# Will this change to a Trainium2 kernel pass its check?

The kernel runs 3 model parts in a row (switch, bloom560, glmedge) on the 8 cores of one Trainium2 chip. It is written with Tile and Bass and kept as a source tree under src/, which a build step joins into one file. The check builds it, runs it in the instruction-level simulator with the race detector on, and compares the outputs with a reference. The source before the change passes.

## The change

~~~diff
--- a/src/bloom560/mlp.py
+++ b/src/bloom560/mlp.py
@@ -2,22 +2,24 @@
 from src.bloom560.outproj import HALVES, row_bias
 from src.common.columns import turned
 from src.common.kernel import ACTF
+BANKS = (6, 2, 7, 3, 4, 5)
 def up(k, ready):
     nc, a, pe, act, s = k.nc, k.a, k.pe, k.act, k.nc.scalar
     ticks = []
     for g in range(FT // 4):
-        bank = a.bank(3 + g % 4)
-        if g >= 4:
-            act.wait(nc.tensor, ticks[g - 4])
-        for m in range(4 * g, 4 * g + 4):
-            for t in range(KT):
-                if g == 0:
-                    ready[t][0].wait(nc.tensor, ready[t][1])
-                w = getattr(a, f"wu2_{t}")
-                last = nc.tensor.matmul(bank[:, 128 * (m % 4) : 128 * (m % 4) + 128], w[:, 512 * g + m % 4 : 512 * g + 512 : 4], a.h3t[:, t, :], start=t == 0, stop=t == KT - 1)
+        if g >= 3:
+            act.wait(nc.tensor, ticks[max(0, g - 6)])
+        bank = a.bank(BANKS[g % 6])
+        out = [bank[:, 128 * m : 128 * m + 128] if g else a.bank(3 + m)[:, 0:128] for m in range(4)]
+        steps = [(m, t) for m in range(4) for t in range(KT)]
+        for m, t in steps if g else sorted(steps, key=lambda x: x[1]):
+            if g == 0:
+                ready[t][0].wait(nc.tensor, ready[t][1])
+            w = getattr(a, f"wu2_{t}")
+            last = nc.tensor.matmul(out[m], w[:, 512 * g + m : 512 * g + 512 : 4], a.h3t[:, t, :], start=t == 0, stop=t == KT - 1)
         pe.wait(s, pe(last))
         for m in range(4 * g, 4 * g + 4):
-            last = s.activation(a.hid2[:, m, :], bank[:, 128 * (m % 4) : 128 * (m % 4) + 128], ACTF.Gelu_apprx_tanh, bias=turned(a, "bloom560_b_up", 8 * (m % 4) + g))
+            last = s.activation(a.hid2[:, m, :], out[m % 4], ACTF.Gelu_apprx_tanh, bias=turned(a, "bloom560_b_up", 8 * (m % 4) + g))
         ticks.append(act(last))
     return ticks
 def down(k, ticks, late):
--- a/src/bloom560/sections.py
+++ b/src/bloom560/sections.py
@@ -17,6 +17,7 @@
     ):
         touch(k, pe="comb", act="z2t", dve="y0b z2")
         k.act.wait(k.nc.scalar, k.act(k.nc.scalar.activation(k.a.y0b[:, 767:768], k.a.zeros[:, 0:1], ACTF.Copy)))
+        warm(k, 4, 8)
         front.norm(k, *combine.combine(k))
         finished(k, k.dve, "z2t")
 def attend(k):
@@ -29,6 +30,7 @@
     ):
         glm_front.constants(k)
         touch(k, pe="wqkv2", act="qa2 vt2 v2 p2", dve="k2 qb2 s2 mix2")
+        warm(k, 3, 3)
         biases = prepare.biases(k)
         warm(k, 3, 14)
         rest(k, "z2t")
--- a/src/switch/sections.py
+++ b/src/switch/sections.py
@@ -41,6 +41,7 @@
             if i % 2:
                 x.turn(i // 2)
         gain = columns.copy_sixes(k, a.bank(1), sixes)
+        warm(k, 3, 5)
         got_b = load.load_bias(k)
         load.load_out_projection(k)
         load.load_own_tokens(k)
@@ -95,7 +96,7 @@
         route.sender(k)
         outproj.begin(k)
         touch(k, pe="wo1", act="sent", dve="h1", bank=6, spare=5)
-        warm(k, 6, 2)
+        warm(k, 6, 6)
         outproj.select(k, outproj.project(k))
         finished(k, k.act, "sent")
         finished(k, k.dve, "sent")
~~~

## Review

The diff rewrites up() in src/bloom560/mlp.py: PSUM banks now come from BANKS = (6, 2, 7, 3, 4, 5), and group 0 writes banks 3 to 6 at once. This look reads the whole of the unchanged file, to find which banks down() uses and which waits stand around group 0.

~~~text
$ cat -n src/bloom560/mlp.py | sed -n '1,70p'
1	from src.bloom560.config import FT, KT
2	from src.bloom560.outproj import HALVES, row_bias
3	from src.common.columns import turned
4	from src.common.kernel import ACTF
5	def up(k, ready):
6	    nc, a, pe, act, s = k.nc, k.a, k.pe, k.act, k.nc.scalar
7	    ticks = []
8	    for g in range(FT // 4):
9	        bank = a.bank(3 + g % 4)
10	        if g >= 4:
11	            act.wait(nc.tensor, ticks[g - 4])
12	        for m in range(4 * g, 4 * g + 4):
13	            for t in range(KT):
14	                if g == 0:
15	                    ready[t][0].wait(nc.tensor, ready[t][1])
16	                w = getattr(a, f"wu2_{t}")
17	                last = nc.tensor.matmul(bank[:, 128 * (m % 4) : 128 * (m % 4) + 128], w[:, 512 * g + m % 4 : 512 * g + 512 : 4], a.h3t[:, t, :], start=t == 0, stop=t == KT - 1)
18	        pe.wait(s, pe(last))
19	        for m in range(4 * g, 4 * g + 4):
20	            last = s.activation(a.hid2[:, m, :], bank[:, 128 * (m % 4) : 128 * (m % 4) + 128], ACTF.Gelu_apprx_tanh, bias=turned(a, "bloom560_b_up", 8 * (m % 4) + g))
21	        ticks.append(act(last))
22	    return ticks
23	def down(k, ticks, late):
24	    nc, a = k.nc, k.a
25	    done = []
26	    for lo, hi in HALVES:
27	        row_bias(k, 1, lo)
28	        for m in range(FT):
29	            k.act.wait(nc.tensor, ticks[m // 4])
30	            if lo == 0 and m % 4 == 0 and m // 4 in late:
31	                nc.tensor.wait_ge(*late[m // 4])
32	            w = getattr(a, f"wd2_{m // 4}")
33	            last = nc.tensor.matmul(a.ps[:, lo:hi], a.hid2[:, m, :], w[:, m % 4, lo:hi], start=False, stop=m == FT - 1, skip_group_check=True)
34	        done.append(k.pe(last))
35	    return done
~~~

The file shows up() on banks 3 to 6 before the change and down() accumulating into a.ps[:, lo:hi] after row_bias; the callers and the extra banks' users were not shown. Since the diff adds banks 2 and 7 and several warm calls, this look asks where bank() and warm are defined and used in src.

~~~text
$ grep -rnE 'def bank|bank\([0-9a-z]|def warm|warm\(|bank=' src
src/bloom560/sections.py:33:        warm(k, 3, 14)
src/bloom560/sections.py:53:        warm(k, 2, 4)
src/bloom560/sections.py:72:        warm(k, 3, 10)
src/bloom560/mlp.py:9:        bank = a.bank(3 + g % 4)
src/bloom560/front.py:7:    warm(k, 4, 8)
src/bloom560/front.py:25:        zt = a.bank(2 + i, dtype=BF)[:, 0:384]
src/bloom560/outproj.py:25:    warm(k, 3, 8)
src/bloom560/outproj.py:42:        zt = a.bank(bank, dtype=BF).rearrange("p (i t) -> p i t", t=128)
src/bloom560/prepare.py:38:    pe.wait(v, pe(columns.turn(k, a.bank(7))))
src/bloom560/prepare.py:39:    cols = dve(v.tensor_copy(a.cols[:], a.bank(7).bitcast(BF)[:, 0 : columns.NT]))
src/bloom560/prepare.py:43:        out = a.bank(7)[:, m : m + 1]
src/bloom560/prepare.py:51:    dve.wait(v, dve(v.tensor_tensor(a.bias2[:, 0:3], a.bank(7)[:, 0:3], a.cols[:, at : at + 3], op=ALU.add)))
src/bloom560/qkv.py:13:        bank, z = a.bank(self.banks[m]), self.z.rearrange("p r k (b j) -> p k b r j", b=2)
src/bloom560/qkv.py:20:        cols, bank, head_a, head_b = slice(512 * c, 512 * c + 512), a.bank(self.banks[m]), slice(0, 64), slice(64, 128)
src/bloom560/qkv.py:37:        vt = a.bank(self.banks[TURNED], dtype=BF)[:, 0:512]
src/switch/experts.py:9:        outs = {t: a.bank(bank)[:, 256 * (t % 2) : 256 * (t % 2) + SLOTS] for t in tiles}
src/switch/experts.py:49:        first, second = a.bank(low)[:, 0 : hi - lo], a.bank(high)[:, 0 : hi - lo]
src/switch/experts.py:70:            out = a.bank(banks[h])[:, (hi - lo) * h * (lo > 0) : (hi - lo) * (h * (lo > 0) + 1)]
src/switch/experts.py:78:            k.act(nc.scalar.copy(a.back[:, :, lo:hi], a.bank(3).rearrange("p (h f) -> p h f", h=2)))
src/switch/fallback.py:9:    turned = a.bank(2, dtype=BF)[:, 0:768]
src/switch/fallback.py:16:    nc, a, ins, out = k.nc, k.a, k.ins, k.a.bank(3)
src/switch/sections.py:23:        warm(k, 3, 12)
src/switch/sections.py:38:        sixes = columns.turn_sixes(k, a.bank(1))
src/switch/sections.py:43:        gain = columns.copy_sixes(k, a.bank(1), sixes)
src/switch/sections.py:97:        touch(k, pe="wo1", act="sent", dve="h1", bank=6, spare=5)
src/switch/sections.py:98:        warm(k, 6, 2)
src/switch/sections.py:103:        rows = columns.turn_rest(k, a.bank(7)[:, 420:])
src/switch/sections.py:104:        warm(k, 6, 6)
src/switch/sections.py:107:        columns.copy_rest(k, a.bank(7)[:, 420:], rows)
src/switch/sections.py:118:        warm(k, 6, 2)
src/switch/route.py:11:    nc, a, v, dve, ps = k.nc, k.a, k.nc.vector, k.dve, k.a.bank(7)
src/switch/route.py:12:    warm(k, 6, 1)
src/switch/route.py:22:    nc, a, v, dve, pe, ps = k.nc, k.a, k.nc.vector, k.dve, k.pe, k.a.bank(7)
src/switch/route.py:23:    warm(k, 6, 3)
src/switch/route.py:68:    bank = a.bank(7, dtype=BF)
src/switch/outproj.py:31:    warm(k, 6, 6)
src/switch/qkv.py:28:    nc, out, in_ = k.nc, tiles(k.a.k1[:, 512 * n : 512 * n + 512]), natural(k.a.bank(2 + n))
src/switch/qkv.py:33:    nc, out, in_ = k.nc, tiles(k.a.qf1[:, 512 * n : 512 * n + 512], back=True), natural(k.a.bank(6 + n))
src/common/warm.py:2:def warm(k, bank, n):
src/common/warm.py:3:    out = k.a.bank(bank) if isinstance(bank, int) else bank
(60 lines in all)
~~~

The grep shows warm in src/common/warm.py, and uses of bank 2 in front.py and bank 7 in prepare.py; the definition of bank was not in the lines. From the hunks of src/bloom560/sections.py, this look asks what scope each warm call falls in, and what runs right before up().

~~~text
$ cat -n src/bloom560/sections.py | sed -n '1,80p'
1	from src.bloom560 import attention, front, load, mlp, outproj, prepare
2	from src.common.kernel import ACTF
3	from src.common.norm import LN_EXP
4	from src.common.order import finished, section
5	from src.common.stream import rest
6	from src.common.warm import touch, warm
7	from src.glmedge import front as glm_front
8	from src.glmedge import load as glm_load
9	from src.glmedge import mlp as glm_mlp
10	from src.switch import combine
11	def begin(k):
12	    with section(
13	        k, "bloom_norm",
14	        pe="ps comb back_in ident z2 zeros",
15	        act="ps zeros y0b mv2 z2t",
16	        dve="ps y0b st2 mv2 z2",
17	    ):
18	        touch(k, pe="comb", act="z2t", dve="y0b z2")
19	        k.act.wait(k.nc.scalar, k.act(k.nc.scalar.activation(k.a.y0b[:, 767:768], k.a.zeros[:, 0:1], ACTF.Copy)))
20	        front.norm(k, *combine.combine(k))
21	        finished(k, k.dve, "z2t")
22	def attend(k):
23	    with section(
24	        k, "bloom_attention",
25	        pe="ps ident vrows vquads wraw2 ba2 wext2 bx2 wqkv2 zall2_0 zall2_1 vt2 qa2 qb2 k2 p2 pt2 v2 nat2 zeros",
26	        act="ps zeros bias2 qa2 vt2 v2 s2 negm2 p2 pt2 mix2",
27	        dve="ps cols bias2 qa2 qb2 k2 v2 alibi2 negm2 s2 pt2 rec2 nat2 mix2",
28	        pool="strip3",
29	    ):
30	        glm_front.constants(k)
31	        touch(k, pe="wqkv2", act="qa2 vt2 v2 p2", dve="k2 qb2 s2 mix2")
32	        biases = prepare.biases(k)
33	        warm(k, 3, 14)
34	        rest(k, "z2t")
35	        load.load_up(k, (6,))
36	        k.dve.wait(k.nc.sync, biases)
37	        load.load_up(k, (2, 7))
38	        load.load_row_biases(k)
39	        load.load_down(k, range(4))
40	        attention.attention(k, biases)
41	def feed(k):
42	    nc = k.nc
43	    with section(
44	        k, "bloom_mlp",
45	        pe="ps zeros ones brow2 ident y0b got2 wo2 z3 h3t hid2 y1b " + " ".join(f"wd2_{i}" for i in range(8)),
46	        act="ps zeros mv2 shift2 z3 h3t hid2 cols r3 gate3",
47	        dve="w3u colv",
48	    ):
49	        touch(k, pe="wo2 wu2_0 wu2_3 wu2_6 wu2_2 wu2_7 wd2_0 wd2_1", act="hid2", dve="z3 h3t")
50	        rest(k, "mix2")
51	        late = load.load_down(k, range(4, 8))
52	        outproj.begin(k)
53	        warm(k, 2, 4)
54	        ticks = outproj.project(k)
55	        k.pe.wait(nc.sync, ticks[-1])
56	        loaded = glm_load.load_gate_up(k)
57	        ready = outproj.norm(k, ticks)
58	        glm_front.own_rows(k)
59	        finished(k, k.dve, "own3")
60	        gelu = mlp.up(k, ready)
61	        finished(k, k.pe, *(f"wu2_{i}" for i in range(8)))
62	        k.pe.wait(nc.sync, k.pe.n)
63	        glm_load.load_down(k)
64	        nc.scalar.preload_act_table_set(LN_EXP)
65	        fold = glm_mlp.Fold(k, loaded)
66	        fold.multiply("gate")
67	        finished(k, k.act, "w3g")
68	        fold.multiply("up")
69	        finished(k, k.act, "w3u")
70	        fold.add("gate", range(8))
71	        done = mlp.down(k, gelu, late)
72	        warm(k, 3, 10)
73	        glm_front.scale(k, glm_front.round_rows(k, done, lambda: fold.add("up", range(4))))
74	        finished(k, k.dve, *"ps st2 mv2 shift2 z3 h3t junk3 r3 strip3 w3g z4".split())
75	        fold.add("up", range(4, 8))
~~~

The same grep left the bodies of touch and the bank accessor unseen, and bank()'s definition was not among the 40 lines printed of 60. From the path src/common/warm.py that it printed, this look asks what src/common/warm.py holds in full: which bytes warm writes, which operands it reads, and whether any semaphore is waited on or raised.

~~~text
$ grep -rnE . src/common/warm.py
1:from src.common.kernel import ACTF
2:def warm(k, bank, n):
3:    out = k.a.bank(bank) if isinstance(bank, int) else bank
4:    for _ in range(n):
5:        k.nc.tensor.matmul(out, k.a.zeros[:, 0:128], k.a.zeros[:], start=True, stop=True)
6:def touch(k, pe="", act="", dve="", bank=7, spare=6):
7:    nc, column = k.nc, k.a.first_column
8:    for name in pe.split():
9:        nc.tensor.matmul(k.a.bank(bank)[0:1, 0:1], column(name), k.a.zeros[:, 0:1], start=True, stop=True)
10:    for names, eng, c, row in ((act, nc.scalar, k.act, 0), (dve, nc.vector, k.dve, 32)):
11:        cells = [column(name) for name in names.split()] + [k.a.bank(spare)[row : row + 1, 0:1]]
12:        for cell in cells:
13:            rows = slice(0, 128) if cell.shape[0] == 128 else slice(row, row + 1)
14:            last = eng.activation(cell, k.a.zeros[rows, 0:1], ACTF.Copy) if eng is nc.scalar else eng.memset(cell, 0.0)
15:        c.wait(eng, c(last))
16:    return k.dve.n
~~~

warm() writes a whole bank from zeros, and section bloom_mlp runs outproj.project, outproj.norm, own_rows and up, then Fold and down. Since those functions may share the new banks 2 and 7, this look asks, starting from the Fold named at sections.py line 65, which PSUM regions src/glmedge/mlp.py names and what it waits on.

~~~text
$ grep -rnE . src/glmedge/mlp.py
1:from src.common.arena import BF
2:from src.common.columns import eight
3:from src.common.kernel import ACTF, ALU
4:from src.common.order import finished
5:from src.common.stream import landed
6:from src.glmedge.config import FT, KT
7:BANKS = (0, 1, 2, 7)
8:class Fold:
9:    def __init__(self, k, loaded):
10:        self.k, self.loaded, self.ticks = k, loaded, {}
11:    def multiply(self, name):
12:        k, s = self.k, self.k.nc.scalar
13:        landed(s, self.loaded[name][0])
14:        w = k.a.w3g if name == "gate" else k.a.w3u
15:        self.ticks[name] = [k.act(s.activation(w[:, 0, t, :], w[:, 0, t, :], ACTF.Copy, scale=eight(k.a, "glmedge_g_m", t))) for t in range(KT)]
16:    def add(self, name, tiles):
17:        k, v = self.k, self.k.nc.vector
18:        if 0 in tiles:
19:            landed(v, self.loaded[name][1])
20:        w = k.a.w3g if name == "gate" else k.a.w3u
21:        for t in tiles:
22:            k.act.wait(v, self.ticks[name][t])
23:            last = v.scalar_tensor_tensor(w[:, 0, t, :], w[:, 1, t, :], eight(k.a, "glmedge_g_m", t, 1), w[:, 0, t, :], op0=ALU.mult, op1=ALU.add)
24:        k.dve(last)
25:def turn(k):
26:    nc, a, act = k.nc, k.a, k.act
27:    ticks = []
28:    for half, bank in enumerate((5, 6)):
29:        out = a.bank(bank, dtype=BF)[:, 0:512]
30:        for t in range(4):
31:            last = nc.tensor.transpose(out[:, 128 * t : 128 * t + 128], a.x4n[:, 4 * half + t :: KT], a.ident[:])
32:        k.pe.wait(nc.scalar, k.pe(last))
33:        ticks.append(act(nc.scalar.copy(a.x4[:, 4 * half : 4 * half + 4, :], out.rearrange("p (k r) -> p k r", k=4))))
34:    return ticks
35:def gate_up(k, turned, touched):
36:    nc, a, pe, v, s, dve, act = k.nc, k.a, k.pe, k.nc.vector, k.nc.scalar, k.dve, k.act
37:    hid = a.hid3[:].rearrange("p m t -> p (m t)")
38:    ticks = []
39:    for i, w in enumerate((a.w3g, a.w3u)):
40:        for first, n in ((0, 4), (4, 2)):
(82 lines in all)
~~~

The lines show that Fold.multiply and Fold.add work on w3g and w3u with no PSUM write, so they do not compete for banks 2 and 7. Project and norm run before up(), with own_rows between norm and up(): this look asks which banks src/bloom560/outproj.py, imported at mlp.py line 2, writes and reads, and which waits the ready entries stand for.

~~~text
$ cat -n src/bloom560/outproj.py | sed -n '1,75p'
1	from src.bloom560.config import EPS, KT
2	from src.common.arena import BF
3	from src.common.columns import eight
4	from src.common.kernel import ACTF, ALU
5	from src.common.warm import warm
6	HALVES = ((0, 512), (512, 1024))
7	def row_bias(k, i, lo, start=False):
8	    return k.nc.tensor.matmul(k.a.ps[:, lo : lo + 512], k.a.ones[0:1, :], k.a.brow2[0:1, i, lo : lo + 512], start=start, stop=False, skip_group_check=True)
9	def begin(k):
10	    nc, a = k.nc, k.a
11	    for lo, _ in HALVES:
12	        row_bias(k, 0, lo, start=True)
13	    for lo, hi, at in ((0, 512, 0), (512, 768, 512), (768, 1024, 0)):
14	        nc.tensor.matmul(a.ps[:, lo:hi], a.ident[:], a.y0b[:, at : at + hi - lo], start=False, stop=False, skip_group_check=True)
15	def project(k):
16	    nc, a = k.nc, k.a
17	    ticks = []
18	    for lo, hi in HALVES:
19	        for r in range(8):
20	            last = nc.tensor.matmul(a.ps[:, lo:hi], a.got2[:, r, :], a.wo2[:, r, lo:hi], start=False, stop=r == 7, skip_group_check=True)
21	        ticks.append(k.pe(last))
22	    return ticks
23	def norm(k, ticks):
24	    nc, a, pe, v, s, dve, act = k.nc, k.a, k.pe, k.nc.vector, k.nc.scalar, k.dve, k.act
25	    warm(k, 3, 8)
26	    for i, (lo, hi) in enumerate(HALVES):
27	        pe.wait(v, ticks[i])
28	        last = v.bn_stats(out=a.st2[:, i, :], in_=a.ps[:, lo:hi])
29	    dve.wait(v, dve(last))
30	    dve.wait(s, dve(v.bn_aggr(out=a.mv2[:], in_=a.st2[:, 0:2, :])))
31	    act.wait(s, act(s.activation(a.mv2[:, 1:2], a.mv2[:, 1:2], ACTF.Ln, bias=EPS)))
32	    rstd = act(s.activation(a.mv2[:, 1:2], a.mv2[:, 1:2], ACTF.Exp, scale=-0.5))
33	    act.wait(v, rstd)
34	    shift = dve(v.scalar_tensor_tensor(a.shift2[:], a.mv2[:, 0:1], -1.0, a.mv2[:, 1:2], op0=ALU.mult, op1=ALU.mult))
35	    first = dve(v.tensor_scalar(a.z3[:, 0:512], a.ps[:, 0:512], a.mv2[:, 0:1], a.mv2[:, 1:2], op0=ALU.subtract, op1=ALU.mult))
36	    dve.wait(s, shift)
37	    second = act(s.activation(a.z3[:, 512:1024], a.ps[:, 512:1024], ACTF.Identity, bias=a.shift2[:], scale=a.mv2[:, 1:2]))
38	    dve.wait(nc.tensor, first)
39	    act.wait(nc.tensor, second)
40	    ready = {}
41	    for tiles, bank, eng in (((0, 2, 3, 5, 6), 2, v), ((1, 4, 7), 7, s)):
42	        zt = a.bank(bank, dtype=BF).rearrange("p (i t) -> p i t", t=128)
43	        for i, t in enumerate(tiles):
44	            last = nc.tensor.transpose(zt[:, i, :], a.z3[:, t::KT], a.ident[:])
45	        pe.wait(eng, pe(last))
46	        for i, t in enumerate(tiles):
47	            out, g, b = a.h3t[:, t, :], eight(a, "bloom560_g_m", t), eight(a, "bloom560_b_m", t)
48	            if eng is s:
49	                ready[t] = act, act(s.activation(out, zt[:, i, :], ACTF.Identity, bias=b, scale=g))
50	            else:
51	                ready[t] = dve, dve(v.tensor_scalar(out, zt[:, i, :], g, b, op0=ALU.mult, op1=ALU.add))
52	    return ready
~~~

Banks 2 and 7 hold the z3 transposes, and every reader of them in norm yields a ready entry that up() makes the tensor engine await in group 0. The banks own_rows uses were not shown. Next hunk: in src/switch/sections.py, does bank 3 hold live data when warm(k, 3, 5) follows copy_sixes?

~~~text
$ cat -n src/switch/sections.py | sed -n '9,88p'
9	from src.switch import attention, experts, front, load, outproj, qkv, route
10	def attend(k):
11	    nc, a = k.nc, k.a
12	    with section(
13	        k, "switch_attention",
14	        pe="ps ident zeros six x1all h1t w_raw qa1 qb1 k1 p1 pt1 v1 nat1 flip",
15	        act="ps x1all junk_s r1 colv h1t qf1 k1 v1 s1 negm1 p1 pt1 mix1",
16	        dve="ps counti row16 colv x1all junk_v r1 h1t side k1 qf1 qa1 qb1 bias_a bias_b s1 negm1 pt1 rec1 nat1 mix1",
17	        pool=constants.ALL + " w_raw six wext2 v1 mix1",
18	    ):
19	        got_s = columns.load_sixes(k)
20	        nc.scalar.preload_act_table_set(LN_EXP)
21	        first = constants.begin(k)
22	        k.pool.wait(nc.tensor, first)
23	        warm(k, 3, 12)
24	        got_i = k.load_index()
25	        got_x = front.load_x(k, 0, 2) | front.load_x(k, 2, 2)
26	        got_w = qkv.load_w(k, qkv.K)
27	        got_x |= front.load_x(k, 4, 4)
28	        got_w |= qkv.load_w(k, qkv.Q, qkv.V)
29	        k.pid, k.pid_sp = k.find(nc.vector, got_i), k.find(nc.sync, got_i)
30	        k.half, k.half_s, k.half_sp = k.pid % 2, k.find(nc.scalar, got_i) % 2, k.pid_sp % 2
31	        got_w = qkv.own_first(k, got_w, k.find(nc.gpsimd, got_i) % 2)
32	        x = front.Tokens(k, got_x)
33	        for i in range(4):
34	            x.square(i)
35	            if i % 2:
36	                x.rstd(i // 2)
37	        nc.tensor.wait_ge(*got_s)
38	        sixes = columns.turn_sixes(k, a.bank(1))
39	        for i in range(4):
40	            x.scale(i)
41	            if i % 2:
42	                x.turn(i // 2)
43	        gain = columns.copy_sixes(k, a.bank(1), sixes)
44	        got_b = load.load_bias(k)
45	        load.load_out_projection(k)
46	        load.load_own_tokens(k)
47	        route.load_gates(k)
48	        load.load_expert(k, "gate")
49	        columns.load_rest(k)
50	        load.load_expert(k, "up")
51	        for engine in (nc.scalar, nc.vector):
52	            k.dve.wait(engine, gain)
53	        for b in (1, 0, 2):
54	            x.out(0, b)
55	        k.pool.wait(nc.tensor, got_w[qkv.K])
56	        first_k = qkv.project(k, qkv.K, 0, x)
57	        k.pool.wait(nc.tensor, got_w[qkv.Q])
58	        first_q = qkv.project(k, qkv.Q, 0, x)
59	        for i in range(4, 8):
60	            x.square(i)
61	        x.rstd(2)
62	        x.rstd(3)
63	        for i in range(4, 8):
64	            x.scale(i)
65	            if i % 2:
66	                x.turn(i // 2)
67	        k.dve.wait(nc.gpsimd, k.dve.n)
68	        ones = k.pool(nc.gpsimd.memset(a.v1[:, :, :, 64:65], 1.0))
69	        late = constants.build(k)
70	        zeros = k.pool(nc.gpsimd.memset(a.mix1[:], 0.0))
71	        bloom_load.load_qkv(k, prepare.zero(k))
72	        keys = [qkv.keys(k, 0, first_k, on_act=True)]
73	        queries = qkv.queries(k, 0, first_q, on_act=True)
74	        for b in range(3):
75	            x.out(1, b)
76	        second_k = qkv.project(k, qkv.K, 1, x)
77	        k.pool.wait(nc.vector, first)
78	        own = qkv.own(k, 0, queries)
79	        keys.append(qkv.keys(k, 1, second_k, on_act=True))
80	        for ticket in got_b:
81	            nc.vector.wait_ge(*ticket)
82	        k.pool.wait(nc.tensor, got_w[qkv.V])
83	        attention.Attention(k, x, ones, {0: [*keys, (k.dve, own)]}, (late, zeros)).run()
84	def dispatch(k):
85	    a = k.a
86	    with section(
87	        k, "switch_dispatch",
88	        pe="ps ident selg compact xo got1 wo1 sel h1 zeros below mown owner mine ones split blocks nrowb six eight sloperow",
~~~

Those lines stop before line 98. They show x.turn(0) and x.turn(1) at line 42 ahead of the new warm(k, 3, 5), while x.out(0, b) at line 54 follows it, so turned data may sit in PSUM then. This look asks which PSUM bytes Tokens of src/switch/front.py, named at line 32, writes in turn and reads in out.

~~~text
$ grep -rnE 'bank|ps\[|PS|def |turned|transpose|wait|offset|out\(|zt|h1t|return|BF|F32|for |self\.' src/switch/front.py
1:from src.common.arena import BF
5:from src.switch.config import D, EPS, KT
8:def load_x(k, first, n):
11:    return dict.fromkeys(range(first, first + n), k.stream.load(k.a.x1all, k.a.x1all[:, first : first + n, :], x[:, i : i + n, :]))
13:    def __init__(self, k, got):
14:        self.k, self.got, self.ticks, self.squared = k, got, {}, {}
15:    def wait(self, engine, *key):
16:        counter, tick = self.ticks[key]
17:        counter.wait(engine, tick)
18:    def square(self, i):
19:        nc, a = self.k.nc, self.k.a
20:        eng, c, junk = (nc.scalar, self.k.act, a.junk_s) if i in ON_ACT else (nc.vector, self.k.dve, a.junk_v)
21:        eng.wait_ge(*self.got[i])
22:        if eng in self.squared:
23:            c.wait(eng, self.squared[eng])
24:        self.squared[eng] = c(mean_square(nc, eng, junk[:], a.x1all[:, i, :], D, a.r1[:, i : i + 1]))
25:        self.ticks["square", i] = c, self.squared[eng]
26:    def rstd(self, j):
27:        a, s, act = self.k.a, self.k.nc.scalar, self.k.act
29:        for i in (2 * j, 2 * j + 1):
30:            self.wait(s, "square", i)
31:        act.wait(s, act(s.activation(r, r, ACTF.Ln, bias=EPS)))
32:        self.ticks["rstd", j] = act, act(s.activation(r, r, ACTF.Exp, scale=-0.5))
33:    def scale(self, i):
34:        x, v = self.k.a.x1all[:, i, :], self.k.nc.vector
35:        self.wait(v, "rstd", i // 2)
36:        self.ticks["scale", i] = self.k.dve, self.k.dve(v.tensor_scalar_mul(x, x, self.k.a.r1[:, i : i + 1]))
37:    def turn(self, j):
38:        a, nc, n = self.k.a, self.k.nc, j // 2
39:        for i in (2 * j, 2 * j + 1):
40:            self.wait(nc.tensor, "scale", i)
41:        for c in range(KT):
43:                self.wait(nc.tensor, "out", 0, c | 1)
44:            for i in (2 * j, 2 * j + 1):
46:                last = nc.tensor.transpose(a.bank(TURNED[c // 2], dtype=BF)[:, at : at + 128], a.x1all[:, i, c::KT], a.ident[:])
48:                self.ticks["turned", n, c // 2] = self.k.pe, self.k.pe(last)
49:    def out(self, n, b):
50:        a, nc = self.k.a, self.k.nc
51:        eng, counter = (nc.scalar, self.k.act) if b == 1 else (nc.vector, self.k.dve)
52:        self.wait(eng, "turned", n, b)
(43 lines in all)
~~~

turn() transposes into a.bank(TURNED[c // 2]) and out() waits on those transposes from the scalar or vector engine, so a turned bank stays live until out reads it. The value of TURNED, at an unprinted line of src/switch/front.py, decides the matter: this look asks what it holds and which bank out(0, b) reads.

~~~text
$ cat -n src/switch/front.py | sed -n '1,62p'
1	from src.common.arena import BF
2	from src.common.columns import six
3	from src.common.kernel import ACTF
4	from src.common.norm import mean_square
5	from src.switch.config import D, EPS, KT
6	TURNED = (0, 4, 5)
7	ON_ACT = (1, 3, 4, 5)
8	def load_x(k, first, n):
9	    half, i = first // 4, first % 4
10	    x = k.ins["switch_x"][512 * half : 512 * half + 512, :].rearrange("(p i) f -> p i f", i=4)
11	    return dict.fromkeys(range(first, first + n), k.stream.load(k.a.x1all, k.a.x1all[:, first : first + n, :], x[:, i : i + n, :]))
12	class Tokens:
13	    def __init__(self, k, got):
14	        self.k, self.got, self.ticks, self.squared = k, got, {}, {}
15	    def wait(self, engine, *key):
16	        counter, tick = self.ticks[key]
17	        counter.wait(engine, tick)
18	    def square(self, i):
19	        nc, a = self.k.nc, self.k.a
20	        eng, c, junk = (nc.scalar, self.k.act, a.junk_s) if i in ON_ACT else (nc.vector, self.k.dve, a.junk_v)
21	        eng.wait_ge(*self.got[i])
22	        if eng in self.squared:
23	            c.wait(eng, self.squared[eng])
24	        self.squared[eng] = c(mean_square(nc, eng, junk[:], a.x1all[:, i, :], D, a.r1[:, i : i + 1]))
25	        self.ticks["square", i] = c, self.squared[eng]
26	    def rstd(self, j):
27	        a, s, act = self.k.a, self.k.nc.scalar, self.k.act
28	        r = a.r1[:, 2 * j : 2 * j + 2]
29	        for i in (2 * j, 2 * j + 1):
30	            self.wait(s, "square", i)
31	        act.wait(s, act(s.activation(r, r, ACTF.Ln, bias=EPS)))
32	        self.ticks["rstd", j] = act, act(s.activation(r, r, ACTF.Exp, scale=-0.5))
33	    def scale(self, i):
34	        x, v = self.k.a.x1all[:, i, :], self.k.nc.vector
35	        self.wait(v, "rstd", i // 2)
36	        self.ticks["scale", i] = self.k.dve, self.k.dve(v.tensor_scalar_mul(x, x, self.k.a.r1[:, i : i + 1]))
37	    def turn(self, j):
38	        a, nc, n = self.k.a, self.k.nc, j // 2
39	        for i in (2 * j, 2 * j + 1):
40	            self.wait(nc.tensor, "scale", i)
41	        for c in range(KT):
42	            if j == 2:
43	                self.wait(nc.tensor, "out", 0, c | 1)
44	            for i in (2 * j, 2 * j + 1):
45	                at = 512 * (c % 2) + 128 * (i % 4)
46	                last = nc.tensor.transpose(a.bank(TURNED[c // 2], dtype=BF)[:, at : at + 128], a.x1all[:, i, c::KT], a.ident[:])
47	            if j % 2 and c % 2:
48	                self.ticks["turned", n, c // 2] = self.k.pe, self.k.pe(last)
49	    def out(self, n, b):
50	        a, nc = self.k.a, self.k.nc
51	        eng, counter = (nc.scalar, self.k.act) if b == 1 else (nc.vector, self.k.dve)
52	        self.wait(eng, "turned", n, b)
53	        for c in (2 * b, 2 * b + 1):
54	            out, in_, g = a.h1t[:, c, 512 * n : 512 * n + 512], a.bank(TURNED[b], dtype=BF)[:, 512 * (c % 2) :][:, 0:512], six(a, "switch_g_a", c)
55	            self.ticks["out", n, c] = counter, counter(eng.activation(out, in_, ACTF.Copy, scale=g) if b == 1 else eng.tensor_scalar_mul(out, in_, g))
~~~

TURNED is (0, 4, 5), so turn and out leave bank 3 alone at the new switch warm. Both bloom warms instead follow touch at the head of a section, where the earlier section's PSUM readers may linger. This look asks what section and finished, imported from src/common/order.py at sections.py line 4, do to order ps between sections.

~~~text
$ cat -n src/common/order.py | sed -n '1,70p'
1	from contextlib import contextmanager
2	class Counter:
3	    def __init__(self, tc, name, engine):
4	        self.sem, self.engine, self.n = tc.alloc_semaphore(name), engine, 0
5	        self.seen = {}
6	    def __call__(self, ins, by=1):
7	        ins.then_inc(self.sem, by)
8	        self.n += by
9	        return self.n
10	    def wait(self, engine, tick):
11	        if tick > self.seen.get(engine, 0):
12	            engine.wait_ge(self.sem, tick)
13	            self.seen[engine] = tick
14	    def reset(self):
15	        self.n, self.seen = 0, {}
16	def finished(k, counter, *names):
17	    k.early.setdefault((counter.sem, counter.n), []).extend(getattr(k.a, x)[:] for x in names)
18	@contextmanager
19	def section(k, name, **uses):
20	    counters = dict(pe=k.pe, act=k.act, dve=k.dve, pool=k.pool)
21	    for c in counters.values():
22	        c.reset()
23	    k.stream.reset()
24	    k.early, done = {}, {}
25	    with k.tc.tile_critical(name=name, done=done):
26	        yield
27	        for which, names in uses.items():
28	            c = counters[which]
29	            assert c.n, (name, which)
30	            done.setdefault((c.sem, c.n), []).extend(getattr(k.a, x)[:] for x in names.split())
31	        for key, tensors in (*k.early.items(), *k.stream.done.items()):
32	            done.setdefault(key, []).extend(tensors)
~~~

Order.py shows that section wraps tile_critical and hands the whole tensor k.a.ps[:] over with the counters' final values, so cross-section order rests on ps spanning the banks. From line 2 of outproj.py, which imports BF from src/common/arena.py, this look asks how bank() maps onto ps and what first_column returns.

~~~text
$ cat -n src/common/arena.py | sed -n '1,64p'
1	from concourse import mybir
2	BF, F32, I32 = mybir.dt.bfloat16, mybir.dt.float32, mybir.dt.int32
3	SIZE = {BF: 2, F32: 4, I32: 4}
4	BYTES = 210_944
5	W0 = 0
6	WD2, WU2, WO2, WQ2 = 0, 65_536, 131_072, 147_456
7	A0 = 158_208
8	C0 = 206_848
9	def nbytes(free, dtype):
10	    n = SIZE[dtype]
11	    for x in free:
12	        n *= x
13	    return n
14	class Arena:
15	    def __init__(self, tc, *plans):
16	        nc = tc.nc
17	        nc.alloc_sbuf_tensor("arena", [128, BYTES], mybir.dt.uint8)
18	        base = nc.sbuf_base - BYTES
19	        self.plan = {}
20	        for plan in plans:
21	            for name, (offset, free, dtype) in plan.items():
22	                assert name not in self.plan and offset % 32 == 0 and offset + nbytes(free, dtype) <= BYTES, name
23	                self.plan[name] = (offset, free, dtype)
24	                setattr(self, name, nc.alloc_sbuf_tensor_at(name, [128, *free], dtype, offset=base + offset))
25	        self.ps = nc.alloc_psum_tensor("ps", [128, 4096], F32)
26	    def first_column(self, name):
27	        column = getattr(self, name)[:]
28	        while len(column.shape) > 2:
29	            column = column[:, 0]
30	        return column[:, 0:1]
31	    def bank(self, b, n=1, dtype=F32):
32	        view = self.ps[:, 512 * b : 512 * (b + n)]
33	        return view if dtype == F32 else view.bitcast(dtype)
34	def stack(base, *items, end=BYTES):
35	    plan, at = {}, base
36	    for name, free, dtype in items:
37	        plan[name] = (at, free, dtype)
38	        at += -(-nbytes(free, dtype) // 32) * 32
39	    assert at <= end, (items[-1][0], at, end)
40	    return plan
~~~

bank(b) is columns 512b to 512b+511 of the one tensor ps, so each bank is separate and each lies inside what section hands over. Still open is own_rows, at sections.py line 58, between norm and up(). This look asks whether src/glmedge/front.py writes or reads banks 2 to 7 there.

~~~text
$ grep -rnE . src/glmedge/front.py
1:import concourse.bass as bass
2:from src.common.kernel import ACTF, ALU
3:from src.common.order import finished
4:from src.common.norm import mean_square
5:from src.bloom560.outproj import HALVES
6:from src.glmedge.config import EPS, R
7:def constants(k):
8:    a, g, pool = k.a, k.nc.gpsimd, k.pool
9:    pool.wait(g, pool(g.memset(a.strip3[:], 0.0)))
10:    pool(g.affine_select(out=a.strip3[:], in_=a.strip3[:], pattern=[[-2, 240]], compare_op=ALU.not_equal, fill=1.0, base=223, channel_multiplier=1))
11:def own_rows(k):
12:    return k.dve(k.nc.vector.tensor_copy(k.a.own3[:], k.a.strip3[:, bass.ds(112 - k.pid * 16, 128)]))
13:def round_rows(k, done, beside):
14:    nc, a, pe, v, s, dve, act = k.nc, k.a, k.pe, k.nc.vector, k.nc.scalar, k.dve, k.act
15:    (lo, mid), (_, hi) = HALVES
16:    pe.wait(v, done[0])
17:    one = dve(v.tensor_copy(a.y1b[:, lo:mid], a.ps[:, lo:mid]))
18:    finished(k, dve, "y1b")
19:    dve.wait(v, one)
20:    dve.wait(v, dve(mean_square(nc, v, a.junk3[:], a.y1b[:, lo:mid], R, a.r3[:, 0:1])))
21:    first = dve(v.tensor_scalar(a.r3[:, 0:1], a.r3[:, 0:1], EPS, None, op0=ALU.add))
22:    beside()
23:    pe.wait(s, done[1])
24:    squared = act(mean_square(nc, s, a.gate3[:, 0:512], a.ps[:, mid:hi], R, a.r3[:, 1:2]))
25:    act.wait(v, squared)
26:    two = dve(v.tensor_copy(a.y1b[:, mid:hi], a.ps[:, mid:hi]))
27:    finished(k, dve, "y1b")
28:    act.wait(s, squared)
29:    dve.wait(s, first)
30:    act.wait(s, act(s.activation(a.r3[:, 1:2], a.r3[:, 1:2], ACTF.Ln, bias=a.r3[:, 0:1])))
31:    rstd = act(s.activation(a.r3[:, 0:1], a.r3[:, 1:2], ACTF.Exp, scale=-0.5))
32:    dve.wait(v, two)
33:    return rstd
34:def scale(k, rstd):
35:    k.act.wait(k.nc.vector, rstd)
36:    k.dve(k.nc.vector.tensor_scalar_mul(k.a.z4[0:32, :], k.a.y1b[0:32, :], k.a.r3[0:32, 0:1]))
~~~

The answer is no: own_rows is one vector copy of strip3 to own3, with no PSUM access, so nothing read uses banks 2 to 7 between norm and up(). Left open: how tile_critical places section-entry waits, and bank 4 and bank 3 use in combine, prepare and line 95 onward.

## Verdict

1. The change gives up() six banks instead of four, makes group 0 run t-major over banks 3 to 6, and adds warm matmuls. 2. Banks 2 and 7 hold the z3 transposes (outproj.py 41-51). Each reader yields a ready entry; group 0 awaits every ready[t] before group 1 writes bank 2, so this is closed. 3. Bank 6 takes touch's spare cells (warm.py 11-15). Group 0 follows the waits at outproj.py 38-39 on later vector and scalar ticks: closed. 4. Reuse: groups 3, 4, 5 and 6 take banks 3, 4, 5 and 6, read by group 0, and wait for ticks[0]; a group 7 takes bank 2 and waits for ticks[1]: closed. 5. Interleaved accumulation opens one region per bank, and arena.py 31-33 makes banks disjoint, so no start flag meets another pending sum. 6. own_rows and Fold touch no PSUM; down() accumulates in columns 0 to 1023, banks 0 and 1: closed. 7. Switch warm(k, 3, 5): turned tokens lie in banks 0, 4 and 5, sixes in bank 1: closed on the lines read. 8. Most weight: warms on banks 4 and 3 at section heads run after touch writes ps. order.py 20-32 hands over all of ps, which likely makes touch wait for earlier readers; tile_critical was not read, so this stays open. The warm at line 98 changes only its count, and its surroundings were not read. Likely outcome: passes.

Forecast: passes.

## The check

~~~text
tile_stack_switch_bloom560_glmedge.py: 40 modules, 1779 lines
Relative error of output 0 in the simulator: 4.142e-03
Relative error of output 1 in the simulator: 6.884e-03
Relative error of output 2 in the simulator: 8.045e-03
1 passed
~~~

## What the pass rests on

The check passed, with relative errors of 4.142e-03, 6.884e-03 and 8.045e-03. A pass leaves open which order matters most; point 4 of the verdict points at the act wait on ticks[max(0, g - 6)]. This look asks how the changed mlp.py writes that guard, and whether another wait on the scalar engine stands between group 0 and group 3 on the tensor engine.

~~~text
$ cat -n src/bloom560/mlp.py | sed -n '1,40p'
1	from src.bloom560.config import FT, KT
2	from src.bloom560.outproj import HALVES, row_bias
3	from src.common.columns import turned
4	from src.common.kernel import ACTF
5	BANKS = (6, 2, 7, 3, 4, 5)
6	def up(k, ready):
7	    nc, a, pe, act, s = k.nc, k.a, k.pe, k.act, k.nc.scalar
8	    ticks = []
9	    for g in range(FT // 4):
10	        if g >= 3:
11	            act.wait(nc.tensor, ticks[max(0, g - 6)])
12	        bank = a.bank(BANKS[g % 6])
13	        out = [bank[:, 128 * m : 128 * m + 128] if g else a.bank(3 + m)[:, 0:128] for m in range(4)]
14	        steps = [(m, t) for m in range(4) for t in range(KT)]
15	        for m, t in steps if g else sorted(steps, key=lambda x: x[1]):
16	            if g == 0:
17	                ready[t][0].wait(nc.tensor, ready[t][1])
18	            w = getattr(a, f"wu2_{t}")
19	            last = nc.tensor.matmul(out[m], w[:, 512 * g + m : 512 * g + 512 : 4], a.h3t[:, t, :], start=t == 0, stop=t == KT - 1)
20	        pe.wait(s, pe(last))
21	        for m in range(4 * g, 4 * g + 4):
22	            last = s.activation(a.hid2[:, m, :], out[m % 4], ACTF.Gelu_apprx_tanh, bias=turned(a, "bloom560_b_up", 8 * (m % 4) + g))
23	        ticks.append(act(last))
24	    return ticks
25	def down(k, ticks, late):
26	    nc, a = k.nc, k.a
27	    done = []
28	    for lo, hi in HALVES:
29	        row_bias(k, 1, lo)
30	        for m in range(FT):
31	            k.act.wait(nc.tensor, ticks[m // 4])
32	            if lo == 0 and m % 4 == 0 and m // 4 in late:
33	                nc.tensor.wait_ge(*late[m // 4])
34	            w = getattr(a, f"wd2_{m // 4}")
35	            last = nc.tensor.matmul(a.ps[:, lo:hi], a.hid2[:, m, :], w[:, m % 4, lo:hi], start=False, stop=m == FT - 1, skip_group_check=True)
36	        done.append(k.pe(last))
37	    return done
~~~

The guard is mlp.py lines 10-11, and in up() no other scalar wait on the tensor engine falls between groups 0 and 3. Removing it only until group 6 would leave banks 3 to 5 open. This look asks where the simulator library raises its race conditions.

~~~text
$ grep -rnE 'RaceCondition|race_detect|RaceDetector' lib/concourse
(library or docs, not printed)
~~~

The grep pointed to lib/concourse/race_detector.pyi, lines 41 to 54, where several exceptions derive from one race class, among them one about PSUM bank conflicts. That could weigh on two engines using one bank at once. This look asks what those lines say counts as a conflict.

~~~text
$ cat -n lib/concourse/race_detector.pyi | sed -n '36,112p'
(library or docs, not printed)
~~~

Those lines describe a conflict class for two engines on one PSUM bank in one quadrant when nothing orders them, reads included, whatever the bytes. So the wait in mlp.py lines 10-11 is what orders groups 3 to 5 after group 0's activations. Does the race detector fire when that wait begins only at group 6?

Group 0 puts its four sums in banks 3, 4, 5 and 6, while BANKS gives groups 3, 4 and 5 the banks 3, 4 and 5 again. The wait on ticks[0] from group 3 on is what keeps those tensor-engine writes behind group 0's Gelu reads on the scalar engine. Starting the wait at group 6, as six rotating banks alone would suggest, leaves group 3's matmuls into bank 3 unordered with group 0's activation from that bank, so the race detector should stop the run.

~~~diff
--- a/src/bloom560/mlp.py
+++ b/src/bloom560/mlp.py
@@ -7,7 +7,7 @@
     nc, a, pe, act, s = k.nc, k.a, k.pe, k.act, k.nc.scalar
     ticks = []
     for g in range(FT // 4):
-        if g >= 3:
+        if g >= 6:
             act.wait(nc.tensor, ticks[max(0, g - 6)])
         bank = a.bank(BANKS[g % 6])
         out = [bank[:, 128 * m : 128 * m + 128] if g else a.bank(3 + m)[:, 0:128] for m in range(4)]
~~~

Data race: the detector likely reports a tensor-engine matmul of group 3, mlp.py line 19, writing bank 3 against group 0's scalar activation on line 22, as a RaceCondition or its PSUM bank conflict.

~~~text
tile_stack_switch_bloom560_glmedge.py: 40 modules, 1779 lines
E   concourse.bass_interp.WorkerRaceCondition: Worker process crashed during simulation: 1 (exit code 1), 2 (exit code 1), 3 (exit code 1), 4 (exit code 1), 5 (exit code 1), 6 (exit code 1), 7 (exit code 1), 8 (exit code 1)
E   Worker 1 raised bass_rust.PsumBankConflict: PSUM bank conflict (core 0): PE WRITE(ps) and the earlier Activation READ(ps) both use PSUM bank 3, partitions 0-31, and nothing orders them: the earlier instruction is Activation instruction #141 and engine PE is only synchronized with Activation instructions through #140. Two engines may not access one 2048-byte PSUM bank within the same 32-partition quadrant at the same time, reads included and whether or not their bytes overlap (here partitions 0-127 on Activation and 0-127 on PE): the bank is one single-ported RAM per partition and the hardware does not arbitrate. On trn2 the NEFF runs to completion and NRT reports TRAINIUM_NC_ERROR_TYPE_PSUM_COLLISION (NRT_EXEC_COMPLETED_WITH_ERR, code 1004), a colliding read can return corrupted data and a colliding Activation or DVE write is mostly dropped; measured for every pairing of a PE write, an Activation read or write and a DVE read or write in one block, clean across quadrants and across banks. Order the two with a semaphore wait, or put them on different banks. (neuron-cc's scheduler f
E   Prior Instruction I-2684 : ACT Activation wait:S[pe]>=160 out=[dt.bfloat16@timed_kernel/hid2_214_set:[[4096, 128], [1, 128]]] in=[dt.float32@ps_set+1536:[[4096, 128], [1, 128]], dt.float32@timed_kernel/cols_96_set:[[35, 128], [1, 1]], 1, 0] func=ActivationFunctionType.Gelu_apprx_tanh  layer=timed_kernel
E   Current Instruction I-2762 :  PE Matmult out=[dt.float32@ps_set+1536:[[4096, 128], [1, 128]]] in=[dt.bfloat16@timed_kernel/h3t_215_set:[[1024, 128], [1, 128]], dt.bfloat16@timed_kernel/wu2_0_185_set+1536:[[4096, 128], [4, 128]]] start_tensor_calc=True stop_tensor_calc=False tile_size=(128, 128) tile_position=(0, 0)  layer=timed_kernel
E   Prior READ AP: PhysicalAccessPattern(ap=[[4096, 128], [1, 128]], offset=1536, dtype=dt.float32, dynamic_ap_info=None, memref='ps', memsetref='ps_set', shape_register=None, bass_ap=None)
E   Current WRITE AP: PhysicalAccessPattern(ap=[[4096, 128], [1, 128]], offset=1536, dtype=dt.float32, dynamic_ap_info=None, memref='ps', memsetref='ps_set', shape_register=None, bass_ap=None)
E   Prior Instruction Traceback:
E     File "test_sim_stack_switch_bloom560_glmedge.py", line 1161, in test_tile_stack_switch_bloom560_glmedge
E       _rtest()
E     File "test_sim_stack_switch_bloom560_glmedge.py", line 867, in test_tile_stack_switch_bloom560_glmedge
E       _ret = tile_stack_switch_bloom560_glmedge_kernel(tc, ins, outs)
E     File "src/main.py:29, in tile_stack_switch_bloom560_glmedge_kernel
E       schedule__run(k)
E     File "src/schedule.py:26, in schedule__run
E       bloom560_sections__feed(k)
E     File "src/bloom560/sections.py:62, in bloom560_sections__feed
E       gelu = bloom560_mlp__up(k, ready)
E     File "src/bloom560/mlp.py:22, in bloom560_mlp__up
E       last = s.activation(a.hid2[:, m, :], out[m % 4], common_kernel__ACTF.Gelu_apprx_tanh, bias=common_columns__turned(a, "bloom560_b_up", 8 * (m % 4) + g))
E   Current Instruction Traceback:
E     File "test_sim_stack_switch_bloom560_glmedge.py", line 1161, in test_tile_stack_switch_bloom560_glmedge
E       _rtest()
E     File "test_sim_stack_switch_bloom560_glmedge.py", line 867, in test_tile_stack_switch_bloom560_glmedge
E       _ret = tile_stack_switch_bloom560_glmedge_kernel(tc, ins, outs)
E     File "src/main.py:29, in tile_stack_switch_bloom560_glmedge_kernel
E       schedule__run(k)
E     File "src/schedule.py:26, in schedule__run
E       bloom560_sections__feed(k)
E     File "src/bloom560/sections.py:62, in bloom560_sections__feed
E       gelu = bloom560_mlp__up(k, ready)
E     File "src/bloom560/mlp.py:19, in bloom560_mlp__up
E       last = nc.tensor.matmul(out[m], w[:, 512 * g + m : 512 * g + 512 : 4], a.h3t[:, t, :], start=t == 0, stop=t == bloom560_config__KT - 1)
E   (The other workers' errors are in this exception's `raised`, and on stderr.)
1 failed
~~~

## Why

In up() of src/bloom560/mlp.py, group 0 places its four sums in banks 3 to 6 of ps, and groups 3, 4 and 5 write banks 3, 4 and 5 again. The tensor engine's wait on ticks[0], starting at group 3, orders those writes after group 0's Gelu reads. With the wait starting at group 6, worker 1 raised PsumBankConflict: group 3's matmul (line 19) and group 0's activation (line 22) met unordered in bank 3. The runs do not isolate banks 4 to 6, the ready waits or the warm calls. In both passing versions of up(), a group that reused an earlier group's bank wrote it after a tensor-engine wait on the tick of the group that last read it; with the wait first at group 6, the run failed.

Read before the verdict: src/bloom560/mlp.py:1-70, src/bloom560/sections.py:1-80, src/bloom560/outproj.py:1-75, src/switch/sections.py:9-88, src/switch/front.py:1-62, src/common/order.py:1-70, src/common/arena.py:1-64.
